# Will this change to a Trainium2 kernel pass its check?

The kernel runs 3 model parts in a row (sana, mpt1b, qwenmoe) on the 8 cores of one Trainium2 chip. It is written with Tile and Bass and kept as a source tree under src/, which a build step joins into one file. The check builds it, runs it in the instruction-level simulator with the race detector on, and compares the outputs with a reference. The source before the change passes.

## The change

~~~diff
--- a/src/schedule.py
+++ b/src/schedule.py
@@ -42,9 +42,9 @@
                 m_ln_in.keep_residual(k, i)
             stream.issue(k, [*m_ups, *m_first[3:4], *m_downs[0:2]])
             mpt_attention(k)
+            mpt_mlp(k)
             m_ln_mid.wait_shared(k, k.nc.sync)
             stream.issue(k, [*m_downs[2:4], *q_first])
-            mpt_mlp(k)
         for t in range(4):
             store_rows(k, 0, t, k.buf[f"y0_{t}"])
         with section(k, "tokens"):
@@ -188,17 +188,16 @@
     m_ln_mid.root(k, 1)
     m_ln_mid.normalize(k, 1)
     m_out.step(k, 2)
+def mpt_mlp(k):
+    acts.use(k, acts.GELU)
+    pe.warm(k, 12, 5)
+    m_up.step(k, 0, 0)
     m_ln_mid.turn(k, 1)
-    pe.warm(k, 12, 5)
     m_ln_mid.root(k, 2)
     m_ln_mid.normalize(k, 2)
+    m_up.step(k, 0, 1)
     m_ln_mid.turn(k, 2)
-    pe.warm(k, 12, 5)
-def mpt_mlp(k):
-    acts.use(k, acts.GELU)
     q_project.load(k)
-    for g in range(2):
-        m_up.step(k, 0, g)
     for g in range(2):
         m_up.turn(k, 0, g)
     for c in range(4):
~~~

## Review

The diff moves m_ln_mid.turn for indices 1 and 2, root and normalize for 2, and the m_up steps in src/schedule.py. What do the whole orders of mpt_attention and mpt_mlp look like around the second hunk, and what follows the moved calls?

~~~text
$ cat -n src/schedule.py | sed -n '150,229p'
150	    up.step(k, 3)
151	    keys.turn(k, 5)
152	    up.turn(k, 3)
153	    acts.use(k, acts.LOG_EXP)
154	    pe.warm(k, 8, 2)
155	    down.step(k, 0)
156	    keys.turn(k, 6)
157	    pe.warm(k, 10, 2)
158	    keys.turn(k, 7)
159	    for i in range(1, 4):
160	        down.step(k, i)
161	def mpt_attention(k):
162	    m_ln_in.measure(k, 0)
163	    m_ln_in.normalize(k, 0)
164	    pe.warm(k, 24, 2)
165	    m_ln_in.turn(k, 0)
166	    pe.warm(k, 20, 2)
167	    for i in range(3):
168	        qkv.keys(k, i)
169	        if i < 2:
170	            m_ln_in.measure(k, i + 1)
171	            m_ln_in.normalize(k, i + 1)
172	        if i:
173	            attend.score(k, i - 1)
174	        if i < 2:
175	            m_ln_in.turn(k, i + 1)
176	        qkv.values(k, i)
177	        qkv.turn(k, i)
178	        if i:
179	            attend.mix(k, i - 1)
180	    attend.score(k, 2)
181	    m_out.step(k, 0)
182	    q_rows.send_residual(k)
183	    attend.mix(k, 2)
184	    m_ln_mid.root(k, 0)
185	    m_ln_mid.normalize(k, 0)
186	    m_out.step(k, 1)
187	    m_ln_mid.turn(k, 0)
188	    m_ln_mid.root(k, 1)
189	    m_ln_mid.normalize(k, 1)
190	    m_out.step(k, 2)
191	    m_ln_mid.turn(k, 1)
192	    pe.warm(k, 12, 5)
193	    m_ln_mid.root(k, 2)
194	    m_ln_mid.normalize(k, 2)
195	    m_ln_mid.turn(k, 2)
196	    pe.warm(k, 12, 5)
197	def mpt_mlp(k):
198	    acts.use(k, acts.GELU)
199	    q_project.load(k)
200	    for g in range(2):
201	        m_up.step(k, 0, g)
202	    for g in range(2):
203	        m_up.turn(k, 0, g)
204	    for c in range(4):
205	        m_down.step(k, 0, c)
206	    m_down.wait_parts(k, 0)
207	    q_rows.send_parts(k)
208	    m_up.step(k, 1, 0)
209	    m_up.step(k, 1, 1)
210	    q_rows.add_up(k)
211	    q_rows.wait_parts(k)
212	    m_down.scatter(k, 0)
213	    q_rows.measure(k)
214	    m_up.turn(k, 1, 0)
215	    q_rows.turn(k)
216	    m_up.turn(k, 1, 1)
217	    m_down.step(k, 1, 0)
218	    q_project.project(k)
219	    for t in range(4):
220	        k.nc.gpsimd.wait_ge(exchange.arrival(k, "y0", t), 16)
221	    k.nc.gpsimd.wait_ge(k.sem("sent"), 16 * ROW_SENDS)
222	def qwen_scores(k, loads):
223	    stream.issue(k, loads)
224	    m_down.step(k, 1, 1)
225	    q_project.rotate(k)
226	    acts.use(k, acts.LOG_EXP)
227	    m_down.step(k, 1, 2)
228	    q_attend.turn(k)
229	    q_attend.score(k)
~~~

The lines show that turn 1 and turn 2 both stood before m_up.step(k, 0, 0) at line 201 and now follow or interleave with it. Where are m_ln_mid, m_up and m_out, names from the diff and those lines, defined and imported?

~~~text
$ grep -rnE 'm_ln_mid|m_up\b|import .*(ln_cols|pe|acts|stream)|m_out\b|ln_mid|"ln_mid' src
src/mpt1b/ln_mid.py:1:from src.common import ln_cols
src/mpt1b/attend.py:29:        nc.scalar.activation(p, s, ACT.Exp, bias=top, accum_out=total).then_inc(a, 1)
src/mpt1b/out.py:5:from src.mpt1b import ln_mid
src/mpt1b/out.py:19:    ln_mid.share(k, i)
src/qwenmoe/rows.py:33:    nc.scalar.activation(b["q.sq"][:], b["q.rows"][:], ACT.Square, accum_out=b["q.ss"][:]).then_inc(k.sem("rms_a"), 1)
src/qwenmoe/attend.py:46:        nc.scalar.activation(p, s, ACT.Exp, bias=b["q.top"][:, h : h + 1], accum_out=b["q.sum"][:, h : h + 1]).then_inc(a, 1)
src/sana/ln_mid.py:1:from src.common import ln_cols
src/sana/out.py:4:from src.sana import ln_mid
src/sana/out.py:20:    ln_mid.share(k, t)
src/schedule.py:2:from src.common import acts, consts, exchange, pe, stream
src/schedule.py:3:from src.common.arena import open_arena, place
src/schedule.py:10:from src.mpt1b import ln_mid as m_ln_mid
src/schedule.py:11:from src.mpt1b import out as m_out
src/schedule.py:13:from src.mpt1b import up as m_up
src/schedule.py:20:from src.sana import down, ln_in, ln_mid, mix, out, plan, project, state, up
src/schedule.py:45:            m_ln_mid.wait_shared(k, k.nc.sync)
src/schedule.py:78:    ln_mid.clear(k)
src/schedule.py:123:    ln_mid.root(k, 0)
src/schedule.py:125:    ln_mid.normalize(k, 0)
src/schedule.py:127:    ln_mid.turn(k, 0)
src/schedule.py:128:    ln_mid.root(k, 1)
src/schedule.py:129:    ln_mid.normalize(k, 1)
src/schedule.py:131:    ln_mid.turn(k, 1)
src/schedule.py:133:    ln_mid.root(k, 2)
src/schedule.py:134:    ln_mid.normalize(k, 2)
src/schedule.py:136:    ln_mid.turn(k, 2)
src/schedule.py:139:    ln_mid.root(k, 3)
src/schedule.py:140:    ln_mid.normalize(k, 3)
src/schedule.py:141:    ln_mid.turn(k, 3)
src/schedule.py:181:    m_out.step(k, 0)
src/schedule.py:184:    m_ln_mid.root(k, 0)
src/schedule.py:185:    m_ln_mid.normalize(k, 0)
src/schedule.py:186:    m_out.step(k, 1)
src/schedule.py:187:    m_ln_mid.turn(k, 0)
src/schedule.py:188:    m_ln_mid.root(k, 1)
src/schedule.py:189:    m_ln_mid.normalize(k, 1)
src/schedule.py:190:    m_out.step(k, 2)
src/schedule.py:191:    m_ln_mid.turn(k, 1)
src/schedule.py:193:    m_ln_mid.root(k, 2)
src/schedule.py:194:    m_ln_mid.normalize(k, 2)
(50 lines in all)
~~~

The grep placed m_ln_mid in src/mpt1b/ln_mid.py, m_up in src/mpt1b/up.py, m_out in src/mpt1b/out.py, and ln_cols in src/common. Which buffers do root, normalize and turn use in src/mpt1b/ln_mid.py, and which waits does wait_shared make?

~~~text
$ cat -n src/mpt1b/ln_mid.py | sed -n '1,70p'
1	from src.common import ln_cols
2	from src.common.exchange import arrival, gather_rows
3	from src.mpt1b.config import COLS, F_MID, G_M
4	NORM = ln_cols.ColumnNorm("mmid", COLS, F_MID, (128, 128), G_M, None)
5	def share(k, i):
6	    ln_cols.share(k, NORM, i, k.buf["m.x1"][:, i, :])
7	def root(k, i):
8	    ln_cols.root(k, NORM, i)
9	def normalize(k, i):
10	    ln_cols.normalize(k, NORM, i, k.buf["m.x1"][:, i, :], k.buf["m.zs"])
11	def turn(k, i):
12	    b = k.buf
13	    ln_cols.turn(k, NORM, i, b["m.zs"], [b["m.h2O"][:, i, 0:128], b["m.h2O"][:, i, 128:256]])
14	    gather_rows(k, b["m.h2T"][:, i].rearrange("p (r g) f -> p r (g f)", g=2), b["m.h2O"][:, i, :], arrival(k, "mh2", i))
15	def wait_shared(k, engine):
16	    for i in range(3):
17	        engine.wait_ge(arrival(k, NORM.tag, i), 16)
~~~

The import lines of the grep name src/mpt1b/up.py as m_up. Which columns does each m_up.step read for a group, on which engine, into which PSUM bank, and with which waits and counts?

~~~text
$ cat -n src/mpt1b/up.py | sed -n '1,70p'
1	from src.common.exchange import arrival
2	from src.common.kit import ACT, BF, P
3	from src.common.pe import chain, flip
4	from src.common.stream import filled
5	from src.mpt1b.config import CHUNKS, F_UP, UP
6	def step(k, i, g):
7	    nc, b, n = k.nc, k.buf, UP[i][g]
8	    if g == 0:
9	        nc.tensor.wait_ge(arrival(k, "mh2", i), 16)
10	    if i == 0:
11	        for j in range(4):
12	            nc.tensor.wait_ge(filled(k, f"m.up{j}"), 16)
13	    nc.tensor.wait_ge(k.free[n % 4], n // 4)
14	    pairs = [(b["m.h2T"][:, i, c, :], b[f"m.up{c // 4}"][:, c % 4, 512 * g : 512 * (g + 1)]) for c in range(CHUNKS)]
15	    chain(nc, k.bank[n % 4][:, :], pairs).then_inc(k.full[n % 4], 1)
16	    if i:
17	        m = F_UP[i - 1][g]
18	        nc.scalar.wait_ge(k.full[4 + m % 3], m // 3 + 1)
19	    nc.scalar.wait_ge(k.full[n % 4], n // 4 + 1)
20	    nc.scalar.activation(b["m.hid"][:, g, :], k.bank[n % 4][:, :], ACT.Gelu_apprx_tanh).then_inc(k.free[n % 4], 1)
21	def turn(k, i, g):
22	    nc, b, n, m = k.nc, k.buf, UP[i][g], F_UP[i][g]
23	    bank = k.bank[4 + m % 3][:].bitcast(BF)
24	    nc.tensor.wait_ge(k.free[n % 4], n // 4 + 1)
25	    nc.tensor.wait_ge(k.free[4 + m % 3], m // 3)
26	    flip(nc, bank, [b["m.hid"][:, g, P * j : P * (j + 1)] for j in range(4)], b["ident"]).then_inc(k.full[4 + m % 3], 1)
27	    nc.vector.wait_ge(k.full[4 + m % 3], m // 3 + 1)
28	    out = b["m.hidT"][:, i, 4 * g : 4 * g + 4, :].rearrange("p r f -> p (r f)")
29	    nc.vector.tensor_copy(out, bank[:, 0:512]).then_inc(k.free[4 + m % 3], 1)
~~~

src/mpt1b/ln_mid.py imports ln_cols from src/common. How does src/common/ln_cols.py order the transposes, the copies out of PSUM and the semaphore increments for each index?

~~~text
$ cat -n src/common/ln_cols.py | sed -n '1,75p'
1	from dataclasses import dataclass
2	from src.common.consts import EPS
3	from src.common.exchange import arrival, gather_rows
4	from src.common.kit import ACT, ALU
5	from src.common.norm import inverse_root_on_pool, stats
6	from src.common.outbox import turn_out
7	@dataclass(frozen=True)
8	class ColumnNorm:
9	    tag: str
10	    cols: int
11	    flips: tuple
12	    blocks: tuple
13	    gain: int
14	    bias: int | None
15	def share(k, s, i, x):
16	    nc, b, sem = k.nc, k.buf, k.sem(s.tag + "_s")
17	    stats(nc, b[s.tag + "st"][:, i], x, s.cols).then_inc(sem, 1)
18	    nc.gpsimd.wait_ge(sem, i + 1)
19	    gather_rows(k, b[s.tag + "got"][:, i], b[s.tag + "st"][:, i, 0, :], arrival(k, s.tag, i))
20	def root(k, s, i):
21	    nc, b, v, mv = k.nc, k.buf, k.sem(s.tag + "_v"), b_of(k, s, "mv")
22	    square = b[s.tag + "tmp"][:, i : i + 1]
23	    nc.vector.wait_ge(arrival(k, s.tag, i), 16)
24	    nc.vector.bn_aggr(mv[:, i, :], b[s.tag + "got"][:, i].rearrange("p r s -> p (r s)")).then_inc(v, 1)
25	    nc.vector.wait_ge(v, 2 * i + 1)
26	    nc.vector.tensor_scalar(square, mv[:, i, 1:2], EPS[0], None, ALU.add).then_inc(v, 1)
27	    nc.gpsimd.wait_ge(v, 2 * i + 2)
28	    inverse_root_on_pool(k, b[s.tag + "r"][:, i : i + 1], square).then_inc(k.sem(s.tag + "_p"), 1)
29	def normalize(k, s, i, x, z):
30	    nc, b, mv = k.nc, k.buf, b_of(k, s, "mv")
31	    nc.vector.wait_ge(k.sem(s.tag + "_p"), i + 1)
32	    if i >= 2:
33	        m = s.flips[i - 2]
34	        nc.vector.wait_ge(k.full[4 + m % 3], m // 3 + 1)
35	    half, inverse = z[:, i % 2, 0 : s.cols], b[s.tag + "r"][:, i : i + 1]
36	    nc.vector.tensor_scalar(half, x, mv[:, i, 0:1], inverse, ALU.subtract, ALU.mult).then_inc(k.sem(s.tag + "_z"), 1)
37	def b_of(k, s, what):
38	    return k.buf[s.tag + what]
39	def turn(k, s, i, z, outs):
40	    nc, b = k.nc, k.buf
41	    m = s.flips[i]
42	    nc.tensor.wait_ge(k.sem(s.tag + "_z"), i + 1)
43	    bank = turn_out(k, m, z[:, i % 2, :], s.blocks)
44	    nc.scalar.wait_ge(k.full[4 + m % 3], m // 3 + 1)
45	    for g, w in enumerate(s.blocks):
46	        gain = b["cols"][0:w, s.gain + g : s.gain + g + 1]
47	        bias = 0.0 if s.bias is None else b["cols"][0:w, s.bias + g : s.bias + g + 1]
48	        last = nc.scalar.activation(outs[g], bank[0:w, 128 * g : 128 * g + 128], ACT.Identity, bias=bias, scale=gain)
49	    last.then_inc(k.free[4 + m % 3], 1)
50	    nc.gpsimd.wait_ge(k.free[4 + m % 3], m // 3 + 1)
~~~

The three files show turn on PE, Activation and Pool, and m_up.step writing m.hid from the Activation engine before turns 1 and 2. Hazards to test are m.hid memory against m.zs and m.h2O, bank and flip counts, and engine order. Which numbers do F_MID, UP, F_UP and the other flip plans hold?

~~~text
$ grep -rnE 'F_MID|F_UP|\bUP\b|F_[A-Z]+ *=|[A-Z_]+ = .*(range|\[\[|\(\()' src/mpt1b
src/mpt1b/down.py:6:from src.mpt1b.config import COLS, DOWN, F_UP, REDUCE
src/mpt1b/down.py:15:        m = F_UP[i][g]
src/mpt1b/ln_mid.py:3:from src.mpt1b.config import COLS, F_MID, G_M
src/mpt1b/ln_mid.py:4:NORM = ln_cols.ColumnNorm("mmid", COLS, F_MID, (128, 128), G_M, None)
src/mpt1b/config.py:9:UP = ((49, 50), (55, 56), (69, 71))
src/mpt1b/config.py:10:DOWN = ((51, 52, 53, 54), (61, 64, 65, 68), (72, 74, 75, 76))
src/mpt1b/config.py:11:LN_IN, PROBS, F_MID, F_UP = 36, 45, (51, 52, 53), ((54, 55), (56, 58), (62, 63))
src/mpt1b/plan.py:59:    free = (sana.QUERY + 3, sana.OUT + 3, sana.OUT + 3, sana.UP + 3)
src/mpt1b/ln_in.py:5:FIRST = ((range(0, 5), False), (range(5, 10), True), (range(10, 16), False))
src/mpt1b/ln_in.py:6:OTHER = ((range(0, 5), True), (range(5, 10), True), (range(10, 16), False))
src/mpt1b/up.py:5:from src.mpt1b.config import CHUNKS, F_UP, UP
src/mpt1b/up.py:7:    nc, b, n = k.nc, k.buf, UP[i][g]
src/mpt1b/up.py:17:        m = F_UP[i - 1][g]
src/mpt1b/up.py:22:    nc, b, n, m = k.nc, k.buf, UP[i][g], F_UP[i][g]
~~~

m_up.step line 20 writes m.hid and ln_mid lines 10 to 14 use m.zs, m.h2O and m.h2T. Where in src are these and the mmid statistics tiles placed, and at which offsets?

~~~text
$ grep -rnE '"?m\.(hid|hidT|zs|h2O|h2T|x1|up[0-9{])|mmid|"m\.hid' src
src/mpt1b/down.py:17:        pairs = [(b["m.hidT"][:, i, r, :], b[f"m.down{r // 2}"][:, r % 2, cols]) for r in range(4 * g, 4 * g + 4)]
src/mpt1b/down.py:39:    nc.vector.tensor_tensor(b["m.ys"][:, i, :], total, b["m.x1"][:, i, :], op=ALU.add).then_inc(k.free[SIDE], 1)
src/mpt1b/ln_mid.py:4:NORM = ln_cols.ColumnNorm("mmid", COLS, F_MID, (128, 128), G_M, None)
src/mpt1b/ln_mid.py:6:    ln_cols.share(k, NORM, i, k.buf["m.x1"][:, i, :])
src/mpt1b/ln_mid.py:10:    ln_cols.normalize(k, NORM, i, k.buf["m.x1"][:, i, :], k.buf["m.zs"])
src/mpt1b/ln_mid.py:13:    ln_cols.turn(k, NORM, i, b["m.zs"], [b["m.h2O"][:, i, 0:128], b["m.h2O"][:, i, 128:256]])
src/mpt1b/ln_mid.py:14:    gather_rows(k, b["m.h2T"][:, i].rearrange("p (r g) f -> p r (g f)", g=2), b["m.h2O"][:, i, :], arrival(k, "mh2", i))
src/mpt1b/plan.py:13:    "m.h2T": ("a", 0, (P, TILES, CHUNKS, P), BF),
src/mpt1b/plan.py:15:    "m.x1": ("keep", 7072, (P, TILES, COLS), F32),
src/mpt1b/plan.py:19:    "mmidst": ("keep", 16224, (P, TILES, 1, 6), F32),
src/mpt1b/plan.py:20:    "mmidgot": ("keep", 16320, (P, TILES, 8, 6), F32),
src/mpt1b/plan.py:25:    "mmidmv": ("keep", 17280, (P, TILES, 2), F32),
src/mpt1b/plan.py:26:    "mmidtmp": ("keep", 17312, (P, TILES), F32),
src/mpt1b/plan.py:27:    "mmidr": ("keep", 17344, (P, TILES), F32),
src/mpt1b/plan.py:37:    "m.zs": ("work", 14048, (P, 2, COLS), BF),
src/mpt1b/plan.py:38:    "m.h2O": ("work", 15200, (P, TILES, COLS), BF),
src/mpt1b/plan.py:49:    "m.hid": ("work", 32928, (P, 2, 512), BF),
src/mpt1b/plan.py:50:    "m.hidT": ("work", 16736, (P, TILES, 8, P), BF),
src/mpt1b/plan.py:60:    up = [(f"m.up{j}", narrow(2 + j), (4, MID), _chunks(w[512 * j : 512 * (j + 1), :]), free[j]) for j in range(4)]
src/mpt1b/up.py:12:            nc.tensor.wait_ge(filled(k, f"m.up{j}"), 16)
src/mpt1b/up.py:14:    pairs = [(b["m.h2T"][:, i, c, :], b[f"m.up{c // 4}"][:, c % 4, 512 * g : 512 * (g + 1)]) for c in range(CHUNKS)]
src/mpt1b/up.py:20:    nc.scalar.activation(b["m.hid"][:, g, :], k.bank[n % 4][:, :], ACT.Gelu_apprx_tanh).then_inc(k.free[n % 4], 1)
src/mpt1b/up.py:26:    flip(nc, bank, [b["m.hid"][:, g, P * j : P * (j + 1)] for j in range(4)], b["ident"]).then_inc(k.full[4 + m % 3], 1)
src/mpt1b/up.py:28:    out = b["m.hidT"][:, i, 4 * g : 4 * g + 4, :].rearrange("p r f -> p (r f)")
src/mpt1b/out.py:17:    nc.vector.tensor_tensor(b["m.x1"][:, i, :], acc, b["m.res"][:, i, :], op=ALU.add).then_inc(k.free[n % 4], 1)
src/qwenmoe/rows.py:8:    nc.vector.tensor_copy(b["q.xs"][:], b["m.x1"][0:ROWS, 0, :]).then_inc(k.sem("q.xs"), 1)
~~~

config.py gives UP[0] as 49 and 50, F_MID as 51, 52, 53 and F_UP[0] as 54, 55; m.hid lies in work at 32928, m.zs at 14048, m.h2O at 15200, m.h2T in a at 0. In src/mpt1b/plan.py, which other tiles share those bytes?

~~~text
$ cat -n src/mpt1b/plan.py | sed -n '1,80p'
1	from src.common.kit import BF, F32, P
2	from src.common.stream import narrow
3	from src.mpt1b.config import CHUNKS, COLS, DIM, MID, QK, TILES
4	from src.sana import config as sana
5	CORE = ("core_a", "core_b", "hbm")
6	SHARDS = {
7	    "mpt1b_w_q": (None, CORE), "mpt1b_w_k": (None, CORE), "mpt1b_w_v": (None, CORE), "mpt1b_w_o": (None, CORE),
8	    "mpt1b_g_m": (CORE,), "mpt1b_w_up": (None, CORE), "mpt1b_w_down": (CORE, None), "mpt1b_slope": (CORE,),
9	}
10	BUFFERS = {
11	    "m.h": ("a", 0, (P, TILES, CHUNKS, P), BF),
12	    "m.mixT": ("b", 4608, (P, TILES, CHUNKS, P), BF),
13	    "m.h2T": ("a", 0, (P, TILES, CHUNKS, P), BF),
14	    "m.res": ("keep", 4832, (P, TILES, COLS), BF),
15	    "m.x1": ("keep", 7072, (P, TILES, COLS), F32),
16	    "m.alibi": ("keep", 13120, (P, 2, 384), F32),
17	    "m.slope": ("keep", 16192, (P, 2), BF),
18	    "m.neg": ("keep", 17472, (P, 2), F32),
19	    "mmidst": ("keep", 16224, (P, TILES, 1, 6), F32),
20	    "mmidgot": ("keep", 16320, (P, TILES, 8, 6), F32),
21	    "mlnst": ("keep", 16896, (P, TILES, 4, 6), F32),
22	    "mlnmv": ("keep", 17184, (P, TILES, 2), F32),
23	    "mlntmp": ("keep", 17216, (P, TILES), F32),
24	    "mlnr": ("keep", 17248, (P, TILES), F32),
25	    "mmidmv": ("keep", 17280, (P, TILES, 2), F32),
26	    "mmidtmp": ("keep", 17312, (P, TILES), F32),
27	    "mmidr": ("keep", 17344, (P, TILES), F32),
28	    "m.max": ("keep", 17376, (P, 6), F32),
29	    "m.sum": ("keep", 17408, (P, 6), F32),
30	    "m.inv": ("keep", 17440, (P, 6), F32),
31	    "m.qkT": ("work", 0, (P, 4, TILES * P), BF),
32	    "m.v": ("work", 3072, (P, TILES, COLS), BF),
33	    "m.s": ("work", 4608, (P, 2, 384), F32),
34	    "m.p": ("work", 7680, (P, 2, 384), BF),
35	    "m.pT": ("work", 9216, (P, 2, 384), BF),
36	    "m.mixO": ("work", 10976, (P, TILES, COLS), BF),
37	    "m.zs": ("work", 14048, (P, 2, COLS), BF),
38	    "m.h2O": ("work", 15200, (P, TILES, COLS), BF),
39	    "m.z": ("work", 24736, (P, 2, DIM), BF),
40	    "m.gap": ("work", 24736, (P, 2, 384), F32),
41	    "m.qk": ("work", 32928, (P, 2, 512), BF),
42	}
43	MLP_BUFFERS = {
44	    "m.part": ("b", 0, (P, TILES, DIM), BF),
45	    "m.got": ("work", 24736, (P, 2, 8, COLS), BF),
46	    "m.y1_0": ("a", 0, (P, 8, COLS), BF),
47	    "m.y1_1": ("a", 4096, (P, 8, COLS), BF),
48	    "m.ys": ("work", 12512, (P, TILES, COLS), BF),
49	    "m.hid": ("work", 32928, (P, 2, 512), BF),
50	    "m.hidT": ("work", 16736, (P, TILES, 8, P), BF),
51	    "m.y1_2": ("a", 8192, (P, 8, COLS), BF),
52	}
53	def _chunks(source):
54	    return lambda slot: [(slot[:, :, :], source.rearrange("(c p) n -> p c n", p=P))]
55	def loads(k):
56	    i, square, w = k.ins, (CHUNKS, COLS), k.ins["mpt1b_w_up"]
57	    places = {"v": (10, None), "q": (0, sana.KV + 6), "k": (1, sana.KV + 7), "o": (11, None)}
58	    first = [(f"m.w{n}", narrow(j), square, _chunks(i[f"mpt1b_w_{n}"][:, :]), after) for n, (j, after) in places.items()]
59	    free = (sana.QUERY + 3, sana.OUT + 3, sana.OUT + 3, sana.UP + 3)
60	    up = [(f"m.up{j}", narrow(2 + j), (4, MID), _chunks(w[512 * j : 512 * (j + 1), :]), free[j]) for j in range(4)]
61	    w = i["mpt1b_w_down"]
62	    free = (sana.DOWN + 3, sana.DOWN + 3, QK[2], QK[2])
63	    down = [(f"m.down{j}", narrow((6, 7, 0, 1)[j]), (2, DIM), _chunks(w[COLS * j : COLS * (j + 1), :]), free[j]) for j in range(4)]
64	    return first, up, down
~~~

The diff keeps one pe.warm(k, 12, 5) and removes another around turns whose counts 52 and 53 select banks 5 and 6. What do warm, chain and flip do, and on which bank does warm write and wait?

~~~text
$ grep -rnE '^( +.*|def .*)$' src/common/pe.py
2:def chain(nc, out, pairs, first=True, close=True):
3:    for i, (lhsT, rhs) in enumerate(pairs):
4:        last = nc.tensor.matmul(out, lhsT, rhs, start=first and i == 0, stop=close and i == len(pairs) - 1)
5:    return last
6:def flip_by_products(nc, bank, blocks, ident):
7:    for j, block in enumerate(blocks):
8:        rows, w = block.shape[0], block.shape[1]
9:        last = nc.tensor.matmul(bank[0:w, 128 * j : 128 * j + rows], block, ident[0:rows, 0:rows], start=True, stop=True)
10:    return last
11:def flip(nc, bank, blocks, ident, pitch=128):
12:    for j, block in enumerate(blocks):
13:        rows, w = block.shape[0], block.shape[1]
14:        last = nc.tensor.transpose(bank[0:w, j * pitch : j * pitch + rows], block, ident[0:rows, 0:rows])
15:    return last
16:def warm(k, n, uses):
17:    k.nc.tensor.wait_ge(k.free[SIDE], uses)
18:    for _ in range(n):
19:        k.nc.tensor.matmul(k.bank[SIDE][:, 0:128], k.buf["ident"][:], k.buf["ident"][:], start=True, stop=True)
~~~

From the ln_mid.share call found at src/mpt1b/out.py:19, which counts and banks does m_out.step use?

~~~text
$ cat -n src/mpt1b/out.py | sed -n '1,40p'
1	from src.common.exchange import arrival
2	from src.common.kit import ALU
3	from src.common.pe import chain
4	from src.common.stream import filled
5	from src.mpt1b import ln_mid
6	from src.mpt1b.config import CHUNKS, COLS, OUT
7	def step(k, i):
8	    nc, b = k.nc, k.buf
9	    n = OUT[i]
10	    nc.tensor.wait_ge(filled(k, "m.wo"), 16)
11	    nc.tensor.wait_ge(arrival(k, "mmix", i), 16)
12	    nc.tensor.wait_ge(k.free[n % 4], n // 4)
13	    acc = k.bank[n % 4][:, 0:COLS]
14	    chain(nc, acc, [(b["m.mixT"][:, i, c, :], b["m.wo"][:, c, :]) for c in range(CHUNKS)]).then_inc(k.full[n % 4], 1)
15	    nc.vector.wait_ge(k.sem(f"m.res{i}"), 16)
16	    nc.vector.wait_ge(k.full[n % 4], n // 4 + 1)
17	    nc.vector.tensor_tensor(b["m.x1"][:, i, :], acc, b["m.res"][:, i, :], op=ALU.add).then_inc(k.free[n % 4], 1)
18	    nc.vector.wait_ge(k.free[n % 4], n // 4 + 1)
19	    ln_mid.share(k, i)
~~~

Warm writes columns 0:128 of bank SIDE after free[SIDE] reaches a count; m.qk shares 32928 with m.hid, m.h shares a 0 with m.h2T; out counts are unseen. The first hunk puts wait_shared and the down2 and down3 issue after mpt_mlp on sync. What else runs on sync, and where is q_project.load?

~~~text
$ grep -rnE 'sync|def (issue|filled|load|send_parts|send_residual|wait_parts|scatter|gather_rows|use)\b|^(OUT|QK|SIDE|VALUES|V)\b.*=|dma_start|free\[SIDE\]' src
src/mpt1b/down.py:25:def wait_parts(k, i):
src/mpt1b/down.py:28:def scatter(k, i):
src/mpt1b/down.py:36:    nc.tensor.wait_ge(k.free[SIDE], REDUCE + i)
src/mpt1b/down.py:39:    nc.vector.tensor_tensor(b["m.ys"][:, i, :], total, b["m.x1"][:, i, :], op=ALU.add).then_inc(k.free[SIDE], 1)
src/mpt1b/down.py:40:    nc.gpsimd.wait_ge(k.free[SIDE], REDUCE + i + 1)
src/mpt1b/config.py:8:QK, V, SCORE, ATTEND, OUT = (28, 30, 36), (29, 33, 39), (31, 37, 42), (34, 40, 45), (44, 47, 48)
src/mpt1b/alibi.py:7:def load(k, part):
src/mpt1b/alibi.py:9:        k.nc.scalar.dma_start(out=k.buf["m.gap"][:], in_=k.table["gap"][:, :, :]).then_inc(k.sem("gap"), 16)
src/mpt1b/alibi.py:12:        k.nc.scalar.dma_start(out=k.buf["m.slope"][:], in_=slope).then_inc(k.sem("gap"), 16)
src/mpt1b/ln_in.py:12:    k.nc.sync.wait_ge(arrival(k, "y0", i + 1), 16)
src/mpt1b/ln_in.py:13:    k.nc.sync.dma_start(out=k.buf["m.res"][:, i, :], in_=rows[:, bass.ds(k.core * COLS, COLS)]).then_inc(k.sem(f"m.res{i}"), 16)
src/mpt1b/attend.py:9:    nc.tensor.wait_ge(k.free[SIDE], TURN + i + 1)
src/mpt1b/qkv.py:34:    nc.tensor.wait_ge(k.free[SIDE], TURN + i)
src/mpt1b/qkv.py:39:    nc.vector.tensor_copy(out, bank[:, 0:512].rearrange("p (g f) -> p g f", g=4)).then_inc(k.free[SIDE], 1)
src/qwenmoe/project.py:7:def load(k):
src/qwenmoe/project.py:11:        nc.scalar.dma_start(out=b["q.bias"][:, COLS * j : COLS * (j + 1)], in_=source).then_inc(k.sem("q.bias"), 16)
src/qwenmoe/project.py:14:        nc.scalar.dma_start(out=b["q." + name][:], in_=source).then_inc(k.sem("q.angles"), 16)
src/qwenmoe/project.py:16:    k.nc.sync.wait_ge(k.free[SIDE], REDUCE + 1)
src/qwenmoe/project.py:17:    k.nc.sync.dma_start(out=k.buf["q.res"][:], in_=k.buf["m.ys"][1:ROWS:2, 0, :]).then_inc(k.sem("q.res"), 16)
src/qwenmoe/rows.py:6:def send_residual(k):
src/qwenmoe/rows.py:11:def send_parts(k):
src/qwenmoe/rows.py:13:def wait_parts(k):
src/sana/mix.py:9:        nc.tensor.wait_ge(k.free[SIDE], STATE + 1)
src/sana/project.py:14:        k.nc.sync.dma_start(out=row[0:1, at : at + HEAD_COLS], in_=source).then_inc(k.sem("brow"), 16)
src/sana/project.py:19:        k.nc.scalar.dma_start(out=row[0:1, at : at + COLS], in_=k.ins[name][:].unsqueeze(0)).then_inc(k.sem("brow"), 16)
src/sana/state.py:10:    nc.tensor.wait_ge(k.free[SIDE], STATE)
src/sana/state.py:24:    last.then_inc(k.free[SIDE], 1)
src/sana/plan.py:79:            k.nc.gpsimd.dma_start(out=out, in_=in_).then_inc(k.sem(f"rest.sana.{name}"), 16)
src/sana/ln_in.py:8:def load(k, t, queue):
src/sana/ln_in.py:10:    queue.dma_start(out=k.buf["x"][:, t, :], in_=rows).then_inc(k.sem(f"x{t}"), 16)
src/sana/ln_in.py:19:            engine.wait_ge(k.free[SIDE], 1)
src/sana/out.py:8:def load(k):
src/sana/out.py:10:    k.nc.sync.dma_start(out=k.buf["xres"][:], in_=source).then_inc(k.sem("xres"), 16)
src/schedule.py:24:    k.nc.sync.dma_start(out=k.outs[out][t * P : (t + 1) * P, :], in_=name.rearrange("p r c -> p (r c)"))
src/schedule.py:45:            m_ln_mid.wait_shared(k, k.nc.sync)
src/schedule.py:57:        k.nc.sync.dma_start(out=outs[2][:, :], in_=k.buf["q.y2"][:].rearrange("t r c -> t (r c)"))
src/schedule.py:62:    k.core = k.nc.sync.partition_id()
src/schedule.py:63:    k.head0 = plan.first_column(k.nc.sync, k.core)
src/schedule.py:65:    ln_in.load(k, 1, k.nc.sync)
src/schedule.py:71:        ln_in.load(k, t, k.nc.sync)
(55 lines in all)
~~~

QK[2] is 36 and OUT 44, 47, 48. Sync waits for free[SIDE] at REDUCE + 1 in src/qwenmoe/project.py:16, while q_project.load puts DMAs on the Activation queue. Which function holds line 16 of src/qwenmoe/project.py, where is it called, and which Qwen tiles lie in b over m.mixT?

~~~text
$ grep -rnE '"q\.[a-zA-Z0-9_]+": \("[ab]"|"q\.bias": |q_project\.|common.*sync|\bsync\b.*(slot|else|if |engine|queue)|^def (issue|filled|gather_rows|use|residual|keep_residual|load_[a-z]+|[a-z]*res[a-z]*)\b|\.dma_start\(out=(dst|slot|out|to)\b|engine\.(wait_ge|dma)|nc\.sync\.wait' src
src/mpt1b/down.py:23:    engine.wait_ge(k.full[n % 4], n // 4 + 1)
src/mpt1b/ln_mid.py:17:        engine.wait_ge(arrival(k, NORM.tag, i), 16)
src/mpt1b/ln_in.py:10:def keep_residual(k, i):
src/mpt1b/ln_in.py:12:    k.nc.sync.wait_ge(arrival(k, "y0", i + 1), 16)
src/qwenmoe/project.py:15:def keep_residual(k):
src/qwenmoe/project.py:16:    k.nc.sync.wait_ge(k.free[SIDE], REDUCE + 1)
src/qwenmoe/rows.py:27:        engine.wait_ge(k.full[n % 4], n // 4 + 1)
src/qwenmoe/plan.py:16:    "q.parts": ("b", 12288, (P, 2048), BF),
src/qwenmoe/plan.py:27:    "q.sc": ("a", 12288, (TOKENS, 2, EXTRA), F32),
src/qwenmoe/plan.py:28:    "q.p": ("a", 14368, (TOKENS, 2, EXTRA), F32),
src/qwenmoe/plan.py:29:    "q.pb": ("a", 16448, (TOKENS, 2, PAST), BF),
src/qwenmoe/plan.py:38:    "q.bias": ("b", 16384, (TOKENS, 3 * COLS), BF),
src/qwenmoe/plan.py:39:    "q.cos": ("b", 17920, (TOKENS, 64), BF),
src/qwenmoe/plan.py:40:    "q.sin": ("b", 18048, (TOKENS, 64), BF),
src/qwenmoe/keys.py:14:    engine.wait_ge(k.full[4 + m % 3], m // 3 + 1)
src/sana/plan.py:75:def load_rests(k):
src/sana/plan.py:79:            k.nc.gpsimd.dma_start(out=out, in_=in_).then_inc(k.sem(f"rest.sana.{name}"), 16)
src/sana/ln_in.py:19:            engine.wait_ge(k.free[SIDE], 1)
src/schedule.py:199:    q_project.load(k)
src/schedule.py:218:    q_project.project(k)
src/schedule.py:225:    q_project.rotate(k)
src/schedule.py:231:    q_project.keep_residual(k)
src/common/acts.py:3:def use(k, tables):
src/common/ln_rows.py:41:        engine.wait_ge(k.full[4 + m % 3], m // 3 + 1)
src/common/stream.py:12:def filled(k, name):
src/common/stream.py:14:def issue(k, loads):
src/common/consts.py:43:            nc.scalar.dma_start(out=out, in_=in_).then_inc(k.sem("vecs"), 16)
src/common/exchange.py:10:def gather_rows(k, dst, src, sem):
~~~

The grep showed keep_residual called at src/schedule.py:231, outside mpt_mlp, and q.bias at b 16384 over m.mixT, b 4608 to 16896. The load remains behind turn 2 on the Activation engine. The body of stream.issue, the body of rows.py senders and acts.use were not read. Does the changed kernel pass?

## Verdict

1. The change puts GELU use, one warm and both m_up.step(k, 0, g) before or between turns 1 and 2, and issues down2, down3 and q_first textually after mpt_mlp.
2. The heaviest memory risk: m.mixT ends at b 4608 + 3 * 16 * 128 * 2 = 16896 (three indices, 16 chunks from the r and g split), and q.bias starts at 16384. q_project.load stays after turn 2. Activation waits for full of flip 53 (ln_cols.py:44), which PE issues after m_out.step(k, 2) in its order (out.py:14). Closed.
3. m.hid and m.qk share work 32928. The hid write waits for chain 49 (up.py:19); PE issues it after qkv.turn(k, 2). Likely closed; the qkv.turn body was read in part.
4. Flips 51, 52, 53, 54 keep their order on banks 4, 5, 6, 4. UP 49 and 50 use banks 1 and 2 after OUT 48, with their own waits (up.py:13). Closed.
5. PE now waits for mh2 0 before turn 1. That gather follows turn 0 on Pool and needs no later turn. Closed on these lines.
6. Sync: wait_shared waits for shares 0 to 2, made in m_out.step; the sync wait for REDUCE + 1 is in keep_residual at schedule.py:231, later. The order likely stays free of a cycle; stream.issue and the row senders remain open, weighed as small.
7. The table used for Identity after GELU is also open. The kernel likely passes.

Forecast: passes.

## The check

~~~text
tile_stack_sana_mpt1b_qwenmoe.py: 42 modules, 1622 lines
Relative error of output 0 in the simulator: 2.831e-03
Relative error of output 1 in the simulator: 4.248e-03
Relative error of output 2 in the simulator: 5.190e-03
1 passed
~~~

## What the pass rests on

The check passed, with output errors 2.831e-03, 4.248e-03 and 5.190e-03. The closed hazard with the largest weight was q.bias over the end of m.mixT, held by the place of q_project.load after turn 2. Does moving the load to the head of mpt_mlp, ahead of that turn, make the check fail there?

q_project.load stays after m_ln_mid.turn(k, 2), where the Activation queue has waited for flip 53, which PE issues after m_out.step(k, 2). That guards m.mixT index 2, b 12800 to 16896, against q.bias at b 16384. At the head of mpt_mlp the last flip wait seen on Activation is for 51, issued before m_out.step(k, 2), so the bias DMA and the PE read should be left unordered.

~~~diff
--- a/src/schedule.py
+++ b/src/schedule.py
@@ -189,6 +189,7 @@
     m_ln_mid.normalize(k, 1)
     m_out.step(k, 2)
 def mpt_mlp(k):
+    q_project.load(k)
     acts.use(k, acts.GELU)
     pe.warm(k, 12, 5)
     m_up.step(k, 0, 0)
@@ -197,7 +198,6 @@
     m_ln_mid.normalize(k, 2)
     m_up.step(k, 0, 1)
     m_ln_mid.turn(k, 2)
-    q_project.load(k)
     for g in range(2):
         m_up.turn(k, 0, g)
     for c in range(4):
~~~

Likely a data race: the race detector should report the q.bias DMA on the Activation queue against a PE read, or the gather write, of m.mixT index 2 in arena b at 16384 to 16896.

~~~text
tile_stack_sana_mpt1b_qwenmoe.py: 42 modules, 1622 lines
E   concourse.bass_interp.WorkerRaceCondition: Worker process crashed during simulation: 2 (exit code 1), 4 (exit code 1), 5 (exit code 1), 6 (exit code 1), 7 (exit code 1), 8 (exit code 1)
E   Worker 2 raised bass_rust.RaceCondition: Multi-core race on timed_kernel/q.bias_204: prior op issued by core 7, current op issued by core 1 (detected on core 1)
E   WRITE(timed_kernel/q.bias_204) without proper synchronization with prior op WRITE(timed_kernel/m.mixT_142) that updates got.mmix2 to 14, but this WRITE only waited on got.mmix2 >= 0. The current op is SDMA packets on HWDGE queue of Activation (qActDynamicHW) engines 0,1,2,3,4,5,6,7,8,9,10,11,12,13,14,15 (#18 on engine 0).
E   Prior Instruction I-2277 :  PL RemoteDMABroadcastHostgenTriggerAnt wait:S[free2]>=12 out=[dt.bfloat16@timed_kernel/m.mixT_142_set+4096:[[6144, 128], [1, 2048]]] in=[dt.bfloat16@timed_kernel/m.mixO_166_set+512:[[768, 128], [1, 256]]] contiguous_bytes=512 remote_sem=195 remote_sem_name=got.mmix2 local_sem_update=SyncUpdate(sync_type='semaphore', id=119, ant_name='sent', update_mode='sem-add-imm', update_value=16, update_reg=None) src_stride_d=0 src_stride_i=262144 src_stride_j=0 dst_stride_s=512 dst_stride_i=262144 dst_stride_j=0 dim_i=128 dim_j=1 dst_shared=False cce=0 cce_dtype=0 replica_group_size=8 port_peer_only=False  layer=timed_kernel
E   Current Instruction I-2355 : ACT DMACopy out=[dt.bfloat16@timed_kernel/q.bias_204_set:[[768, 16], [1, 256]]] in=[dt.bfloat16@qwenmoe_b_q_set:[[0, 16], [1, 256]]] queue=qActDynamicHW mode=Copy oob_is_err=True cce_op=AluOpType.bypass single_packet=False ant_dge_precooked=True  update:S[q.bias]+=16 layer=timed_kernel
E   Prior WRITE AP: PhysicalAccessPattern(ap=[[6144, 128], [1, 256]], offset=5888, dtype=dt.bfloat16, dynamic_ap_info=None, memref='timed_kernel/m.mixT_142', memsetref='timed_kernel/m.mixT_142_set', shape_register=None, bass_ap=None)
E   Current WRITE AP: PhysicalAccessPattern(ap=[[768, 16], [1, 256]], offset=0, dtype=dt.bfloat16, dynamic_ap_info=None, memref='timed_kernel/q.bias_204', memsetref='timed_kernel/q.bias_204_set', shape_register=None, bass_ap=None)
E   Shadow view of prior WRITE:635
E   Shadow view of current WRITE:1388
E   Prior Instruction Traceback:
E     File "test_sim_stack_sana_mpt1b_qwenmoe.py", line 1161, in test_tile_stack_sana_mpt1b_qwenmoe
E       _rtest()
E     File "test_sim_stack_sana_mpt1b_qwenmoe.py", line 867, in test_tile_stack_sana_mpt1b_qwenmoe
E       _ret = tile_stack_sana_mpt1b_qwenmoe_kernel(tc, ins, outs)
E     File "src/main.py:8, in tile_stack_sana_mpt1b_qwenmoe_kernel
E       schedule__run(tc, ins, outs)
E     File "src/schedule.py:44, in schedule__run
E       schedule__mpt_attention(k)
E     File "src/schedule.py:183, in schedule__mpt_attention
E       mpt1b_attend__mix(k, 2)
E     File "src/mpt1b/attend.py:63, in mpt1b_attend__mix
E       common_exchange__gather_rows(k, k.buf["m.mixT"][:, i].rearrange("p (r g) f -> p r (g f)", g=2), b["m.mixO"][:, i, :], common_exchange__arrival(k, "mmix", i))
E     File "src/common/exchange.py:11, in common_exchange__gather_rows
E       common_exchange___send(k, dst, src, sem, repeat="R p f -> S p R f")
E     File "src/common/exchange.py:9, in common_exchange___send
E       return k.nc.gpsimd.remote_dma_broadcast_einops(dst, src, remote_sem=sem, local_sem=k.sem("sent"), **pattern)
E     File "concourse/bass.py", line 830, in remote_dma_broadcast_einops
E   Current Instruction Traceback:
E     File "test_sim_stack_sana_mpt1b_qwenmoe.py", line 1161, in test_tile_stack_sana_mpt1b_qwenmoe
E       _rtest()
E     File "test_sim_stack_sana_mpt1b_qwenmoe.py", line 867, in test_tile_stack_sana_mpt1b_qwenmoe
E       _ret = tile_stack_sana_mpt1b_qwenmoe_kernel(tc, ins, outs)
E     File "src/main.py:8, in tile_stack_sana_mpt1b_qwenmoe_kernel
E       schedule__run(tc, ins, outs)
E     File "src/schedule.py:45, in schedule__run
E       schedule__mpt_mlp(k)
E     File "src/schedule.py:192, in schedule__mpt_mlp
E       qwenmoe_project__load(k)
E     File "src/qwenmoe/project.py:11, in qwenmoe_project__load
E       nc.scalar.dma_start(out=b["q.bias"][:, qwenmoe_config__COLS * j : qwenmoe_config__COLS * (j + 1)], in_=source).then_inc(k.sem("q.bias"), 16)
E   caused by RuntimeError: in instruction I-2355: OpDebugInfo(OpDebugInfoData { op_name: None, tensorizer_id: None, filename: Some("tile_stack_sana_mpt1b_qwenmoe.py"), lineno: Some(1011), bass_funcname: Some("qwenmoe_project__load"), kernel_name: Some("test_tile_stack_sana_mpt1b_qwenmoe:timed_kernel"), 
E   (The other workers' errors are in this exception's `raised`, and on stderr.)
1 failed
~~~

## Why

In the changed mpt_mlp of src/schedule.py, q_project.load still follows m_ln_mid.turn(k, 2). q.bias starts at 16384 in arena b, inside the end of m.mixT. Before the load, Activation waits in src/common/ln_cols.py:44 for flip 53, which PE issues after m_out.step(k, 2), itself behind the mmix 2 arrival. With the load at the head of mpt_mlp, the race detector reported the q.bias DMA against the gather write of m.mixT, with got.mmix2 waited on only as >= 0. That run does not isolate turn 2's wait: the Activation waits for chain 49 (src/mpt1b/up.py:19) and flip 52 also follow m_out.step(k, 2) on PE, and the load passed over them too. Nor does it test the other reorderings. In these runs the q.bias load passed after turn 2 and raced at the head of mpt_mlp.

Read before the verdict: src/schedule.py:150-229, src/mpt1b/ln_mid.py:1-70, src/mpt1b/up.py:1-70, src/common/ln_cols.py:1-75, src/mpt1b/plan.py:1-80, src/mpt1b/out.py:1-40.
